# Will this change to a Trainium2 kernel pass its check?

The kernel runs 3 model parts in a row (pythia1b, helium, granmoe) on the 8 cores of one Trainium2 chip. It is written with Tile and Bass and kept as a source tree under src/, which a build step joins into one file. The check builds it, runs it in the instruction-level simulator with the race detector on, and compares the outputs with a reference. The source before the change passes.

## The change

~~~diff
--- a/src/common/arena.py
+++ b/src/common/arena.py
@@ -3,7 +3,7 @@
 from concourse import mybir
 BF16, F32 = mybir.dt.bfloat16, mybir.dt.float32
 WIDTH = {BF16: 2, F32: 4}
-PHASES = ("front", "qkv", "attend", "up", "down_b", "down_a", "fold", "gate_up", "hdown", "decode", "final")
+PHASES = ("front", "v", "qk", "attend", "up", "down_b", "down_a", "fold", "gate_up", "hdown", "decode", "final")
 ZONES = {"const": (0, 7168), "w1": (7168, 61440), "w2": (68608, 32768), "w3": (101376, 40960), "act": (142336, 70400)}
 TOTAL = 212736
 BANKS = 8
--- a/src/common/consts.py
+++ b/src/common/consts.py
@@ -15,18 +15,17 @@
 ]
 def diagonal(k, ap, shift, value):
     return k.pool.affine_select(out=ap, in_=ap, pattern=[[-1, ap.shape[-1]]], base=-shift, channel_multiplier=1, compare_op=OPS.not_equal, fill=value)
-def identity(k):
-    k.settle("pool", k.pool.memset(k.a["ident"], 0.0))
-    k.ident_made = k.done("pool", diagonal(k, k.a["ident"], 0, 1.0))
-def rest(k):
+def emit(k):
     pool, a = k.pool, k.a
+    k.settle("pool", pool.memset(a["ident"], 0.0))
+    diagonal(k, a["ident"], 0, 1.0)
     pool.memset(a["eps_ln"], EPS_LN)
     pool.memset(a["eps"], EPS)
     pool.memset(a["ones"], 1.0)
-    pool.memset(a["turn"], 0.0)
     k.settle("pool", pool.memset(a["causal"], 0.0))
+    causal = a["causal"]
+    pool.affine_select(out=causal, in_=causal, pattern=[[-1, P]], base=0, channel_multiplier=1, compare_op=OPS.is_ge, fill=MASKED)
+    k.settle("pool", pool.memset(a["turn"], 0.0))
     k.settle("pool", diagonal(k, a["turn"], 32, -1.0))
-    diagonal(k, a["turn"], -32, 1.0)
-    causal = pool.affine_select(out=a["causal"], in_=a["causal"], pattern=[[-1, P]], base=0, channel_multiplier=1, compare_op=OPS.is_ge, fill=MASKED)
-    k.consts_made = k.done("pool", causal)
+    k.settle("pool", diagonal(k, a["turn"], -32, 1.0))
 
--- a/src/common/norms.py
+++ b/src/common/norms.py
@@ -9,9 +9,9 @@
 def inverse_root(k, out, total, width, eps):
     k.settle("act", k.act.activation(out, total, ACT.Ln, bias=eps, scale=1.0 / width))
     return k.done("act", k.act.activation(out, out, ACT.Exp, scale=-0.5))
-def row_moments_on_act(k, sums, rows, junk):
-    width = rows.shape[-1]
+def mean_on_act(k, sums, rows, junk):
     k.settle("act", k.act.activation(junk, rows, ACT.Identity, accum_out=sums[:, 0:1]))
-    k.settle("act", k.act.mul(sums[:, 1:2], sums[:, 0:1], -1.0 / width))
+    k.settle("act", k.act.mul(sums[:, 1:2], sums[:, 0:1], -1.0 / rows.shape[-1]))
+def squares_on_act(k, sums, rows, junk):
     return k.done("act", k.act.activation(junk, rows, ACT.Square, bias=sums[:, 1:2], accum_out=sums[:, 2:3]))
 
--- a/src/common/vectors.py
+++ b/src/common/vectors.py
@@ -7,7 +7,7 @@
     parts = (("pythia1b_g_a", GAIN_A), ("pythia1b_b_a", BIAS_A), ("pythia1b_g_m", GAIN_M), ("pythia1b_b_m", BIAS_M), ("helium_g_m", GAIN_H), ("granmoe_g_a", GAIN_G))
     for n, (name, column) in enumerate(parts):
         v = k.ins[name].rearrange("(r c) -> r c", c=OWN)
-        (k.act if n < 4 else k.pool).dma_start(out=rows[column // 2 : column // 2 + v.shape[0], :], in_=v)
+        k.act.dma_start(out=rows[column // 2 : column // 2 + v.shape[0], :], in_=v)
     for n, name in enumerate(("cos", "sin")):
         k.pool.dma_start(out=k.a["trig_raw"][:, :, n, :], in_=k.ins["pythia1b_" + name].rearrange("(n p) e -> p n e", p=P))
     raw = k.a["bias_raw"]
@@ -23,7 +23,6 @@
 def spread_gains(k):
     k.bank(3)
     out = k.a.bf16(3, P, 2, 44)
-    k.hold(k.pe, k.ident_made)
     for j in range(2):
         rows = k.a["vec_rows"].rearrange("r (q j) -> r j q", j=2)[:, j, :]
         last = k.pe.transpose(out[:, j, :], rows, k.a["ident"][:44, :44])
--- a/src/granmoe/config.py
+++ b/src/granmoe/config.py
@@ -4,6 +4,8 @@
 CHUNKS = 3
 ROWS = 112
 NEW = 96
+LANES = 4
+LANE_ROWS = 80
 HEAD = 64
 TURNED = 32
 TILES = 8
--- a/src/granmoe/decode.py
+++ b/src/granmoe/decode.py
@@ -2,7 +2,7 @@
 from src.common.kit import ACT, ALU
 from src.helium.mlp import roots
 from src.common.shapes import CORES, P
-from src.granmoe.config import CHUNKS, NEW, PADDED, PAIRS, ROWS, SCORE_SCALE, SEQS, TILES, WIDTH
+from src.granmoe.config import CHUNKS, NEW, PADDED, PAIRS, PAST, ROWS, SCORE_SCALE, SEQS, TILES, WIDTH
 def by_group(ap):
     return ap.rearrange("p g (r a) -> p r a g", a=2)
 def clear(k):
@@ -34,14 +34,14 @@
     k.dve.tensor_tensor(k.a["g_q"], by_group(out[:, 0:2, :]), mask, ALU.mult)
     key = out[:, 2, :].rearrange("p (r a) -> p r a", a=2)
     k.dve.tensor_tensor(k.a["g_ktmp"], key, mask[:, :, :, 0], ALU.mult)
-    k.dve.tensor_tensor(k.a["keys_t"][:, :, 2, NEW], k.a["g_ktmp"][:, :, 0], k.a["g_ktmp"][:, :, 1], ALU.add)
+    k.dve.tensor_tensor(k.a["keys_t"][:, :, PAST], k.a["g_ktmp"][:, :, 0], k.a["g_ktmp"][:, :, 1], ALU.add)
     k.dve.tensor_tensor(k.a["g_v"], out[:, 3, :], k.a["g_root"], ALU.mult)
 def scores(k):
     out = k.a.f32(3, ROWS, CHUNKS, 48)
     for pair in range(PAIRS):
         q = k.a["g_q"][:, pair, :, :].rearrange("p a g -> p (a g)")
         for chunk in range(CHUNKS):
-            k.pe.matmul(out[:, chunk, 4 * pair : 4 * pair + 4], k.a["keys_t"][:, pair, chunk, :], q, start=True, stop=True)
+            k.pe.matmul(out[:, chunk, 4 * pair : 4 * pair + 4], k.a["keys_t"][:, pair, ROWS * chunk : ROWS * (chunk + 1)], q, start=True, stop=True)
     top = k.a["g_top"]
     k.dve.tensor_reduce(top[:, 0, :], out.rearrange("p l n -> p n l"), axis=mybir.AxisListType.X, op=ALU.max)
     k.pool.partition_all_reduce(top[:, 1, :], top[:, 0, :], ROWS, bass_isa.ReduceOp.max)
--- a/src/granmoe/load.py
+++ b/src/granmoe/load.py
@@ -1,11 +1,14 @@
 from src.common.shapes import P
-from src.granmoe.config import CHUNKS, HEAD, PAST, ROWS
-def cache(k, name):
-    past, loads = k.ins["granmoe_" + name][:, 0], []
+from src.granmoe.config import CHUNKS, HEAD, LANES, PAST, ROWS
+def keys(k):
+    past = k.ins["granmoe_k_past"][:, 0].rearrange("b (p l) e -> p b (l e)", l=LANES)
+    return [("k_past", k.a["k_past"], past)]
+def values(k):
+    past, loads = k.ins["granmoe_v_past"][:, 0], []
     for c in range(CHUNKS):
         rows = min(ROWS, PAST - c * ROWS)
-        out = k.a[name][:rows, c, :].rearrange("p (b e) -> p b e", e=HEAD)
-        loads.append((f"{name}{c}", out, past[:, c * ROWS : c * ROWS + rows, :].rearrange("b p e -> p b e")))
+        out = k.a["v_past"][:rows, c, :].rearrange("p (b e) -> p b e", e=HEAD)
+        loads.append((f"v_past{c}", out, past[:, c * ROWS : c * ROWS + rows, :].rearrange("b p e -> p b e")))
     return loads
 def projections(k):
     loads = []
--- a/src/granmoe/plan.py
+++ b/src/granmoe/plan.py
@@ -1,16 +1,16 @@
 from src.common.arena import BF16, F32
 from src.common.shapes import P
-from src.granmoe.config import CHUNKS, HEAD, NEW, PADDED, PAIRS, ROWS, SEQS, TILES
+from src.granmoe.config import CHUNKS, HEAD, LANE_ROWS, LANES, NEW, PADDED, PAIRS, ROWS, SEQS, TILES
 SMALL = 8192
 BUFFERS = [
-    ("k_past", "act", 0, (ROWS, CHUNKS, SEQS * HEAD), BF16, "front", "front"),
+    ("k_past", "act", 0, (LANE_ROWS, SEQS, LANES * HEAD), BF16, "front", "v"),
     ("v_past", "w3", 16384, (ROWS, CHUNKS, SEQS * HEAD), BF16, "gate_up", "decode"),
     ("g_wq", "act", 27648, (P, TILES, 2 * HEAD), BF16, "front", "attend"),
     ("g_wk", "act", 29696, (P, TILES, HEAD), BF16, "front", "attend"),
     ("g_wv", "act", 30720, (P, TILES, HEAD), BF16, "front", "attend"),
     ("f_tmp", "act", 31744, (P, 2, TILES * 2 * HEAD), F32, "front", "attend"),
     ("g_wo", "w2", 28160, (P, 2, 1024), BF16, "gate_up", "final"),
-    ("keys_t", "act", 49152, (P, PAIRS, CHUNKS, ROWS), BF16, "front", "decode"),
+    ("keys_t", "act", 49152, (P, PAIRS, CHUNKS * ROWS), BF16, "front", "decode"),
     ("f_q", "act", 57216, (P, TILES, 2, 2 * HEAD), BF16, "front", "decode"),
     ("f_k", "act", 61312, (P, TILES, 2 * HEAD), BF16, "front", "decode"),
     ("f_v", "act", 63360, (P, TILES, 2 * HEAD), BF16, "front", "decode"),
--- a/src/granmoe/prepare.py
+++ b/src/granmoe/prepare.py
@@ -1,6 +1,6 @@
 from src.common.kit import ALU
 from src.common.shapes import P
-from src.granmoe.config import CHUNKS, HEAD, NEW, PAIRS, ROWS, TILES
+from src.granmoe.config import CHUNKS, HEAD, LANE_ROWS, LANES, NEW, PAST, ROWS, TILES
 from src.pythia1b.plan import GAIN_G
 GROUP = 3
 def constants(k):
@@ -12,18 +12,22 @@
     k.settle("pool", k.pool.memset(pick[NEW : NEW + 1, :], 1.0))
 def transpose_keys(k, group, bank):
     k.bank(bank)
-    out = k.a.bf16(bank, P, GROUP, CHUNKS, ROWS)
+    k.hold(k.pe, k.loaded["k_past"])
+    out = k.a.bf16(bank, P, GROUP, LANES, LANE_ROWS)
     for g in range(GROUP):
-        pair = group * GROUP + g
-        for c in range(CHUNKS):
-            k.hold(k.pe, k.loaded[f"k_past{c}"])
-            keys = k.a["k_past"][:, c, P * pair : P * (pair + 1)]
-            rows = ROWS if c < CHUNKS - 1 else NEW
-            last = k.pe.transpose(out[:, g, c, :rows], keys[:rows], k.a["ident"][:rows, :rows])
-        last = k.pe.transpose(out[:, g, c, NEW:], keys[: ROWS - NEW], k.a["ident"][: ROWS - NEW, : ROWS - NEW])
+        for lane in range(LANES):
+            for parity in range(2):
+                b = 2 * (group * GROUP + g) + parity
+                keys = k.a["k_past"][:, b, HEAD * lane : HEAD * (lane + 1)]
+                half = out[HEAD * parity : HEAD * (parity + 1), g, lane, :]
+                last = k.pe.transpose(half, keys, k.a["ident"][:LANE_ROWS, :LANE_ROWS])
     k.hold(k.act, k.done("pe", last))
-    pairs = slice(group * GROUP, (group + 1) * GROUP)
-    k.release(bank, k.done("act", k.act.copy(k.a["keys_t"][:, pairs, :, :], out)))
+    pairs = k.a["keys_t"][:, group * GROUP : (group + 1) * GROUP, :PAST]
+    k.keys_made = k.done("act", k.act.copy(pairs.rearrange("p g (s l) -> p g l s", l=LANES), out))
+    k.release(bank, k.keys_made)
+def repeat_keys(k):
+    k.hold(k.pool, k.keys_made)
+    k.done("pool", k.pool.tensor_copy(k.a["keys_t"][:, :, PAST:], k.a["keys_t"][:, :, : CHUNKS * ROWS - PAST]))
 def _turned(k, w, heads, out):
     cos, sin = k.a["g_trig"][:, 0, :], k.a["g_trig"][:, 1, :]
     size = TILES * heads * HEAD
--- a/src/pythia1b/norm.py
+++ b/src/pythia1b/norm.py
@@ -1,5 +1,5 @@
 from src.common.kit import ACT, ALU
-from src.common.norms import inverse_root, row_moments, row_moments_on_act
+from src.common.norms import inverse_root, mean_on_act, row_moments, squares_on_act
 def shift_and_scale(k, n, mark):
     x, s = k.a["x"][:, n, :], k.a["norm_scale"][:, n, :]
     k.hold(k.dve, mark)
@@ -17,12 +17,12 @@
     k.hold(k.dve, k.loaded["x0"])
     first = row_moments(k, stats[:, 0, :, :], moments[:, 0, :], x[:, 0, :])
     sums, scale = k.a["act_sums"], k.a["norm_scale"]
-    k.hold(k.act, k.loaded["x1"], k.consts_made)
+    k.hold(k.act, k.loaded["x1"])
     ready = [None] * 3
-    middle = row_moments_on_act(k, sums, x[:, 1, :], k.a["junk"])
+    mean_on_act(k, sums, x[:, 1, :], k.a["junk"])
     k.hold(k.act, first)
     root0 = root_of(k, 0)
-    k.hold(k.act, middle)
+    k.hold(k.act, squares_on_act(k, sums, x[:, 1, :], k.a["junk"]))
     root1 = inverse_root(k, scale[:, 1, 0:1], sums[:, 2:3], 2048, k.a["eps_ln"])
     k.hold(k.act, root1)
     shift1 = k.done("act", k.act.activation(scale[:, 1, 1:2], sums[:, 1:2], ACT.Identity, scale=scale[:, 1, 0:1]))
--- a/src/pythia1b/plan.py
+++ b/src/pythia1b/plan.py
@@ -2,24 +2,24 @@
 from src.common.shapes import HALF, OWN, P, T, TILES
 BUFFERS = [
     ("x", "w1", 0, (P, 3, 2048), BF16, "front", "front"),
-    ("w_v", "w1", 12288, (P, 8, 512), BF16, "front", "qkv"),
-    ("w_q", "w1", 20480, (P, 8, 512), BF16, "front", "qkv"),
-    ("w_k", "w1", 28672, (P, 8, 512), BF16, "front", "qkv"),
-    ("h_a", "w1", 36864, (P, TILES, T), BF16, "front", "qkv"),
+    ("w_v", "w1", 12288, (P, 8, 512), BF16, "front", "v"),
+    ("w_q", "w1", 20480, (P, 8, 512), BF16, "front", "qk"),
+    ("w_k", "w1", 28672, (P, 8, 512), BF16, "front", "qk"),
+    ("h_a", "w1", 36864, (P, TILES, T), BF16, "front", "qk"),
     ("h_m", "w1", 49152, (P, TILES, T), BF16, "front", "up"),
     ("w_up", "w2", 0, (P, 8, 2048), BF16, "front", "up"),
     ("w_o", "w3", 0, (P, 2, 2048), BF16, "front", "down_a"),
     ("w_down", "w3", 8192, (P, 8, 2048), BF16, "front", "down_a"),
     ("hid", "act", 0, (P, 8, T), BF16, "attend", "down_a"),
-    ("q_t", "act", 6144, (P, 2, T), BF16, "qkv", "attend"),
-    ("k_t", "act", 7680, (P, 2, T), BF16, "qkv", "attend"),
-    ("junk", "act", 9216, (P, 2048), BF16, "front", "front"),
-    ("v_r", "act", 9216, (P, 3, OWN), BF16, "qkv", "attend"),
-    ("probs", "act", 10752, (P, 3, T), BF16, "attend", "attend"),
-    ("probs_t", "act", 13056, (P, 3, T), BF16, "attend", "attend"),
+    ("q_t", "act", 6144, (P, 2, T), BF16, "qk", "attend"),
+    ("k_t", "act", 7680, (P, 2, T), BF16, "qk", "attend"),
+    ("junk", "act", 12288, (P, 2048), BF16, "front", "front"),
+    ("v_r", "act", 13824, (P, 3, OWN), BF16, "v", "attend"),
+    ("probs", "act", 11520, (P, 3, T), BF16, "attend", "attend"),
+    ("probs_t", "act", 9216, (P, 3, T), BF16, "attend", "attend"),
     ("mix_t", "act", 15360, (P, 2, T), BF16, "attend", "down_a"),
     ("rope_tab", "act", 16896, (64, 2, T), BF16, "front", "attend"),
-    ("rope_tmp", "act", 18432, (64, 2, T), F32, "qkv", "attend"),
+    ("rope_tmp", "act", 18432, (64, 2, T), F32, "qk", "attend"),
     ("send_b", "act", 21504, (P, TILES, HALF), BF16, "down_b", "fold"),
     ("recv_b", "act", 27648, (P, 8, 2 * HALF), BF16, "up", "fold"),
     ("send_a", "act", 6144, (P, TILES, HALF), BF16, "down_a", "gate_up"),
--- a/src/pythia1b/prompt.py
+++ b/src/pythia1b/prompt.py
@@ -1,40 +1,49 @@
-from src.common import consts, vectors
+from src.common import vectors
+from src.common.shapes import P
 from src.granmoe import load as g_load
 from src.granmoe import prepare
 from src.pythia1b import attend, load, mlp, norm, project, rope, spread
 UP_BANKS = (0, 1, 2, 3, 0, 1, 2, 3)
+def warm(k, count, bank=0):
+    for _ in range(count):
+        k.pe.matmul(k.a.f32(bank, P, P), k.a["ident"], k.a["ones"], start=True, stop=True)
 def front(k):
     k.h_a_ready, k.h_m_ready, k.turned = [None] * 16, [None] * 16, []
-    consts.identity(k)
-    consts.rest(k)
-    prepare.constants(k)
-    vectors.widen_biases(k)
     k.stream.feed(load.prompt(k))
-    k.stream.feed(g_load.cache(k, "k_past"))
+    k.stream.feed(g_load.keys(k))
     k.stream.feed(load.projections(k))
     k.stream.feed(g_load.projections(k))
     k.stream.feed(load.mlp(k))
+    vectors.widen_biases(k)
+    k.act.preload_act_table_set("natural_log_exp_and_others")
     vectors.spread_gains(k)
     rope.tables(k)
     norm.emit(k)
-    for group in range(4):
-        prepare.transpose_keys(k, group, group % 2)
+    warm(k, 24)
 def projections(k):
     filled = {}
     for n in range(3):
-        for pair in range(6):
+        for pair in range(4):
             filled[pair] = spread.transpose(k, n, pair)
-    for pair in range(6):
+        if n == 0:
+            warm(k, 16)
+        if n < 2:
+            prepare.transpose_keys(k, n, 4 + n)
+    for pair in range(4):
         spread.evacuate(k, pair, filled[pair])
-    for d in range(4):
-        project.values(k, d)
-    for pair in (6, 7):
-        for n in range(3):
-            filled[pair] = spread.transpose(k, n, pair)
-        spread.evacuate(k, pair, filled[pair])
-    for d in range(4, 16):
+    for step in range(4):
+        for d in (2 * step, 2 * step + 1):
+            project.values(k, d)
+        if step % 2:
+            for pair in (step + 3, step + 4):
+                for n in range(3):
+                    filled[pair] = spread.transpose(k, n, pair)
+                spread.evacuate(k, pair, filled[pair])
+    for d in range(8, 16):
         last = project.values(k, d)
     project.evacuate_values(k, last)
+    for group in (2, 3):
+        prepare.transpose_keys(k, group, 2 + group)
     for d in range(16):
         last = project.channels(k, "w_q", d, 2)
     q = project.evacuate_channels(k, "q_t", 2, last)
@@ -57,6 +66,10 @@
     scored = [attend.scores(k, n, banks[n]) for n in range(3)]
     powers = [attend.softmax(k, n, banks[n], scored[n]) for n in range(3)]
     divided = [attend.divide(k, n, powers[n]) for n in range(3)]
+    k.act.preload_act_table_set("gelu_apprx_tanh_and_others")
+    k.hold(k.pool, divided[-1])
+    prepare.fold_weights(k)
+    prepare.repeat_keys(k)
     filled.append(mlp.up(k, 2, 2))
     for f in range(3):
         mlp.gelu(k, f, UP_BANKS[f], filled[f])
--- a/src/pythia1b/rope.py
+++ b/src/pythia1b/rope.py
@@ -4,7 +4,6 @@
 def tables(k):
     k.bank(2)
     out = k.a.bf16(2, 64, 2, T)
-    k.hold(k.pe, k.ident_made)
     for n in range(ROWS):
         for which in range(2):
             for half in range(2):
@@ -15,7 +14,7 @@
     k.release(2, k.tables_made)
 def swap(k, name, bank, ready):
     k.bank(bank)
-    k.hold(k.pe, ready, k.consts_made)
+    k.hold(k.pe, ready)
     return k.done("pe", k.pe.matmul(k.a.f32(bank, 64, T), k.a["turn"], k.a[name][0:64, 0, :], start=True, stop=True))
 def turn(k, name, bank, swapped):
     tab, tmp, v = k.a["rope_tab"], k.a["rope_tmp"], k.a[name][0:64, 0, :]
--- a/src/pythia1b/spread.py
+++ b/src/pythia1b/spread.py
@@ -1,7 +1,7 @@
 from src.common.kit import ALU
 from src.common.shapes import P, T
 from src.pythia1b.plan import BIAS_A, BIAS_M, GAIN_A, GAIN_M
-BANK = (6, 7, 2, 3, 4, 5, 6, 7)
+BANK = (6, 7, 2, 3, 6, 7, 2, 3)
 def transpose(k, n, pair):
     k.hold(k.pe, k.normed[n])
     if n == 0:
--- a/src/schedule.py
+++ b/src/schedule.py
@@ -1,4 +1,4 @@
-from src.common import vectors
+from src.common import consts, vectors
 from src.granmoe import decode, prepare
 from src.granmoe import finish as g_finish
 from src.granmoe import load as g_load
@@ -7,12 +7,14 @@
 from src.helium import mlp as h_mlp
 from src.pythia1b import finish, old_mlp, prompt
 def run(k):
+    with k.open("constants"):
+        consts.emit(k)
+        prepare.constants(k)
     vectors.load(k)
     with k.open("prompt") as section:
         prompt.front(k)
         ks = prompt.projections(k)
         k.stream.feed(h_load.gate_or_up(k, "w_gate", "w_gate"), k.now("pe"))
-        prepare.fold_weights(k)
         prompt.attention_and_up(k, ks)
         k.stream.feed(h_load.gate_or_up(k, "w_up", "h_up"), k.up_done)
         prompt.down_second_half(k)
@@ -29,7 +31,7 @@
     finish.fold(k, 1, k.a["recv_b"], k.a["own_b"], 0)
     finish.squares(k, k.a["own_b"])
     finish.hand_over(k)
-    for name, out, in_ in g_load.cache(k, "v_past"):
+    for name, out, in_ in g_load.values(k):
         k.sp.dma_start(out=out, in_=in_)
     finish.store(k, 1, "b", 2)
     h_mlp.root(k)
~~~

## Review

The diff reshapes k_past at act offset 0, moves junk, v_r, probs and probs_t in the act zone and splits the phase qkv into v and qk in PHASES of src/common/arena.py. From that hunk: how does the arena place buffers, use phases, and check overlaps?

~~~text
$ cat -n src/common/arena.py | sed -n '1,75p'
1	import math
2	from contextlib import contextmanager
3	from concourse import mybir
4	BF16, F32 = mybir.dt.bfloat16, mybir.dt.float32
5	WIDTH = {BF16: 2, F32: 4}
6	PHASES = ("front", "qkv", "attend", "up", "down_b", "down_a", "fold", "gate_up", "hdown", "decode", "final")
7	ZONES = {"const": (0, 7168), "w1": (7168, 61440), "w2": (68608, 32768), "w3": (101376, 40960), "act": (142336, 70400)}
8	TOTAL = 212736
9	BANKS = 8
10	class Buffer:
11	    def __init__(self, name, zone, offset, shape, dtype, first, last):
12	        self.name, self.shape, self.dtype = name, shape, dtype
13	        self.bytes = math.prod(shape[1:]) * WIDTH[dtype]
14	        self.start = ZONES[zone][0] + offset
15	        self.span = range(PHASES.index(first), PHASES.index(last) + 1)
16	        assert offset % 32 == 0 and offset + self.bytes <= ZONES[zone][1], f"{name}: does not fit its zone"
17	    def clashes(self, other):
18	        bytes_meet = self.start < other.start + other.bytes and other.start < self.start + self.bytes
19	        return bytes_meet and self.span.start < other.span.stop and other.span.start < self.span.stop
20	class Arena:
21	    def __init__(self, nc, base, banks, plans):
22	        self.nc, self.base, self.bank = nc, base, banks
23	        self.buffers = {}
24	        for plan in plans:
25	            for row in plan:
26	                new = Buffer(*row)
27	                assert new.name not in self.buffers, f"{new.name}: placed twice"
28	                for old in self.buffers.values():
29	                    assert not new.clashes(old), f"{new.name} and {old.name} share bytes in one phase"
30	                self.buffers[new.name] = new
31	        self.tensors, self.touched = {}, set()
32	    def __getitem__(self, name):
33	        self.touched.add(name)
34	        return self.whole(name)
35	    def whole(self, name):
36	        if name.startswith("bank"):
37	            return self.bank[int(name[4:])][:, :]
38	        if name not in self.tensors:
39	            b = self.buffers[name]
40	            self.tensors[name] = self.nc.alloc_sbuf_tensor_at(name, list(b.shape), b.dtype, offset=self.base + b.start)
41	        return self.tensors[name][tuple(slice(None) for _ in self.buffers[name].shape)]
42	    def f32(self, bank, parts, *dims):
43	        self.touched.add(f"bank{bank}")
44	        flat = self.bank[bank][:parts, : math.prod(dims)]
45	        return _shaped(flat, dims)
46	    def bf16(self, bank, parts, *dims):
47	        self.touched.add(f"bank{bank}")
48	        n = math.prod(dims)
49	        flat = self.bank[bank][:parts, : (n + 1) // 2].bitcast(BF16)
50	        return _shaped(flat[:, :n], dims)
51	def _shaped(flat, dims):
52	    if len(dims) == 1:
53	        return flat
54	    names = "abcd"[: len(dims)]
55	    pattern = f"p ({' '.join(names)}) -> p {' '.join(names)}"
56	    return flat.rearrange(pattern, **dict(zip(names[1:], dims[1:])))
57	@contextmanager
58	def open_arena(nc, plans):
59	    from contextlib import ExitStack
60	    with ExitStack() as stack:
61	        base = -(-nc.sbuf_base // 32) * 32
62	        stack.enter_context(nc.sbuf_tensor("arena_slab", [128, TOTAL // 4], F32))
63	        banks = [stack.enter_context(nc.psum_tensor(f"bank{b}", [128, 512], F32)) for b in range(BANKS)]
64	        yield Arena(nc, base, banks, plans)
~~~

The lines show that placement asserts byte clashes only between buffers whose phase spans overlap, and that phase names go through PHASES.index. From the removed name qkv and the changed names: which lines of src/ still use qkv, consts_made, ident_made, keys_t, k_past, or define hold, done, settle, bank, release and open?

~~~text
$ grep -rnE 'qkv|consts_made|ident_made|keys_made|"keys_t"|k_past|def (hold|done|settle|bank|release|open|now|feed)|"(front|attend)", "(front|attend|v|qk)"' src
src/main.py:17:        "granmoe_k_past": HEADS, "granmoe_v_past": HEADS,
src/common/kit.py:18:    def open(self, name):
src/common/kit.py:20:    def hold(self, engine, *marks):
src/common/kit.py:22:    def done(self, engine, inst):
src/common/kit.py:24:    def settle(self, engine, inst):
src/common/kit.py:28:    def now(self, engine):
src/common/kit.py:31:    def bank(self, number):
src/common/kit.py:34:    def release(self, number, *marks):
src/common/arena.py:6:PHASES = ("front", "qkv", "attend", "up", "down_b", "down_a", "fold", "gate_up", "hdown", "decode", "final")
src/common/arena.py:58:def open_arena(nc, plans):
src/common/stream.py:16:    def feed(self, loads, *after):
src/common/order.py:47:def hold(k, engine, marks):
src/common/consts.py:20:    k.ident_made = k.done("pool", diagonal(k, k.a["ident"], 0, 1.0))
src/common/consts.py:31:    k.consts_made = k.done("pool", causal)
src/common/vectors.py:26:    k.hold(k.pe, k.ident_made)
src/pythia1b/norm.py:20:    k.hold(k.act, k.loaded["x1"], k.consts_made)
src/pythia1b/rope.py:7:    k.hold(k.pe, k.ident_made)
src/pythia1b/rope.py:18:    k.hold(k.pe, ready, k.consts_made)
src/pythia1b/plan.py:4:    ("x", "w1", 0, (P, 3, 2048), BF16, "front", "front"),
src/pythia1b/plan.py:5:    ("w_v", "w1", 12288, (P, 8, 512), BF16, "front", "qkv"),
src/pythia1b/plan.py:6:    ("w_q", "w1", 20480, (P, 8, 512), BF16, "front", "qkv"),
src/pythia1b/plan.py:7:    ("w_k", "w1", 28672, (P, 8, 512), BF16, "front", "qkv"),
src/pythia1b/plan.py:8:    ("h_a", "w1", 36864, (P, TILES, T), BF16, "front", "qkv"),
src/pythia1b/plan.py:14:    ("q_t", "act", 6144, (P, 2, T), BF16, "qkv", "attend"),
src/pythia1b/plan.py:15:    ("k_t", "act", 7680, (P, 2, T), BF16, "qkv", "attend"),
src/pythia1b/plan.py:16:    ("junk", "act", 9216, (P, 2048), BF16, "front", "front"),
src/pythia1b/plan.py:17:    ("v_r", "act", 9216, (P, 3, OWN), BF16, "qkv", "attend"),
src/pythia1b/plan.py:18:    ("probs", "act", 10752, (P, 3, T), BF16, "attend", "attend"),
src/pythia1b/plan.py:19:    ("probs_t", "act", 13056, (P, 3, T), BF16, "attend", "attend"),
src/pythia1b/plan.py:21:    ("rope_tab", "act", 16896, (64, 2, T), BF16, "front", "attend"),
src/pythia1b/plan.py:22:    ("rope_tmp", "act", 18432, (64, 2, T), F32, "qkv", "attend"),
src/pythia1b/plan.py:37:    ("vec_rows", "const", 352, (44, OWN), BF16, "front", "front"),
src/pythia1b/plan.py:40:    ("stats", "const", 1024, (P, 3, 4, 6), F32, "front", "front"),
src/pythia1b/plan.py:41:    ("moments", "const", 1312, (P, 3, 2), F32, "front", "front"),
src/pythia1b/plan.py:42:    ("norm_scale", "const", 1344, (P, 3, 2), F32, "front", "front"),
src/pythia1b/plan.py:43:    ("act_sums", "const", 1376, (P, 4), F32, "front", "front"),
src/pythia1b/plan.py:44:    ("row_max", "const", 1408, (P, 3, 2), F32, "front", "attend"),
src/pythia1b/plan.py:45:    ("row_sum", "const", 1440, (P, 3, 2), F32, "front", "attend"),
src/pythia1b/plan.py:46:    ("trig_raw", "const", 1472, (P, 3, 2, 32), BF16, "front", "front"),
src/pythia1b/prompt.py:13:    k.stream.feed(g_load.cache(k, "k_past"))
(51 lines in all)
~~~

The result shows the phase qkv in src/ only in rows that the diff rewrites plus PHASES, and hold, done, settle, bank and open defined in src/common/kit.py with hold in order.py. From those definitions: what do open, settle, done, bank and release order, and does open place a barrier?

~~~text
$ cat -n src/common/kit.py | sed -n '1,60p'
1	from concourse import mybir
2	from src.common.order import ENGINES, Bank, Count, Section, hold
3	from src.common.stream import Stream
4	ALU = mybir.AluOpType
5	ACT = mybir.ActivationFunctionType
6	class Kit:
7	    def __init__(self, tc, arena, ins, outs):
8	        self.tc, self.nc, self.a, self.ins, self.outs = tc, tc.nc, arena, ins, outs
9	        self.pe, self.act, self.dve = tc.nc.tensor, tc.nc.scalar, tc.nc.vector
10	        self.pool, self.sp = tc.nc.gpsimd, tc.nc.sync
11	        self.counts = {name: Count(tc, "count_" + name) for name in ENGINES}
12	        self.banks = [Bank(b) for b in range(8)]
13	        self.section, self.seen = None, {}
14	        self.stream = Stream(self)
15	        self.loaded = {}
16	    def all_counts(self):
17	        return [*self.counts.values(), *self.stream.slots]
18	    def open(self, name):
19	        return Section(self, name)
20	    def hold(self, engine, *marks):
21	        hold(self, engine, marks)
22	    def done(self, engine, inst):
23	        return self.counts[engine].mark(inst)
24	    def settle(self, engine, inst):
25	        mark = self.done(engine, inst)
26	        self.hold(getattr(self, engine), mark)
27	        return mark
28	    def now(self, engine):
29	        count = self.counts[engine]
30	        return (count.sem, count.value)
31	    def bank(self, number):
32	        self.hold(self.pe, *self.banks[number].free)
33	        self.banks[number].free = ()
34	    def release(self, number, *marks):
35	        self.banks[number].free += marks
~~~

The same grep showed hold at line 47 of src/common/order.py. In this file: how are marks counted and waited for?

~~~text
$ cat -n src/common/order.py | sed -n '1,75p'
1	ENGINES = ("pe", "act", "dve", "pool")
2	class Count:
3	    def __init__(self, tc, name, step=1):
4	        self.sem, self.step, self.value = tc.alloc_semaphore(name), step, 0
5	    def mark(self, inst):
6	        inst.then_inc(self.sem, self.step)
7	        self.value += self.step
8	        return (self.sem, self.value)
9	class Bank:
10	    def __init__(self, number):
11	        self.number, self.free = number, ()
12	class Section:
13	    def __init__(self, k, name):
14	        self.k, self.name, self.finished = k, name, {}
15	    def finish(self, names, *marks):
16	        for name in names.split():
17	            self.finished[name] = marks
18	    def __enter__(self):
19	        k = self.k
20	        assert k.section is None
21	        k.section, k.seen = self, {}
22	        for count in k.all_counts():
23	            count.value = 0
24	        for bank in k.banks:
25	            bank.free = ()
26	        k.a.touched.clear()
27	        self.done = {}
28	        self.critical = k.tc.tile_critical(name=self.name, done=self.done)
29	        self.critical.__enter__()
30	        return self
31	    def __exit__(self, kind, value, trace):
32	        k = self.k
33	        if kind is None:
34	            self.list_done()
35	        k.section = None
36	        return self.critical.__exit__(kind, value, trace)
37	    def list_done(self):
38	        k = self.k
39	        ends = [(c.sem, c.value) for c in k.counts.values() if c.value]
40	        lists = {(c.sem, c.value): [] for c in k.all_counts() if c.value}
41	        free = {f"bank{b.number}": b.free for b in k.banks}
42	        for name in sorted(k.a.touched):
43	            marks = self.finished.get(name) or free.get(name) or ends
44	            for mark in marks:
45	                lists.setdefault(mark, []).append(k.a.whole(name))
46	        self.done.update(lists)
47	def hold(k, engine, marks):
48	    for mark in marks:
49	        if mark is None:
50	            continue
51	        sem, value = mark
52	        key = (id(engine), id(sem))
53	        if k.seen.get(key, 0) < value:
54	            engine.wait_ge(sem, value)
55	            k.seen[key] = value
~~~

order.py lines 19 to 46 show that a section resets values and hands Tile a done map of touched buffers; neither file shows a barrier at entry. From tile_critical at order.py line 28: where do the libraries define its dependencies at entry and what done means?

~~~text
$ grep -rnE 'tile_critical|class .*Critical|critical.*done|done.*critical' lib/concourse
(library or docs, not printed)
~~~

The order.py lines showed how section counts work but not which buffers each engine uses in the reordered front. From the prompt.py hunk of the diff: what is the whole old order of front, projections and attention_and_up?

~~~text
$ cat -n src/pythia1b/prompt.py | sed -n '1,80p'
1	from src.common import consts, vectors
2	from src.granmoe import load as g_load
3	from src.granmoe import prepare
4	from src.pythia1b import attend, load, mlp, norm, project, rope, spread
5	UP_BANKS = (0, 1, 2, 3, 0, 1, 2, 3)
6	def front(k):
7	    k.h_a_ready, k.h_m_ready, k.turned = [None] * 16, [None] * 16, []
8	    consts.identity(k)
9	    consts.rest(k)
10	    prepare.constants(k)
11	    vectors.widen_biases(k)
12	    k.stream.feed(load.prompt(k))
13	    k.stream.feed(g_load.cache(k, "k_past"))
14	    k.stream.feed(load.projections(k))
15	    k.stream.feed(g_load.projections(k))
16	    k.stream.feed(load.mlp(k))
17	    vectors.spread_gains(k)
18	    rope.tables(k)
19	    norm.emit(k)
20	    for group in range(4):
21	        prepare.transpose_keys(k, group, group % 2)
22	def projections(k):
23	    filled = {}
24	    for n in range(3):
25	        for pair in range(6):
26	            filled[pair] = spread.transpose(k, n, pair)
27	    for pair in range(6):
28	        spread.evacuate(k, pair, filled[pair])
29	    for d in range(4):
30	        project.values(k, d)
31	    for pair in (6, 7):
32	        for n in range(3):
33	            filled[pair] = spread.transpose(k, n, pair)
34	        spread.evacuate(k, pair, filled[pair])
35	    for d in range(4, 16):
36	        last = project.values(k, d)
37	    project.evacuate_values(k, last)
38	    for d in range(16):
39	        last = project.channels(k, "w_q", d, 2)
40	    q = project.evacuate_channels(k, "q_t", 2, last)
41	    for d in range(16):
42	        spread.rescale(k, d)
43	    for d in range(16):
44	        last = project.channels(k, "w_k", d, 4)
45	        if d == 7:
46	            swapped = rope.swap(k, "q_t", 6, q[0])
47	            k.turned.append(rope.turn(k, "q_t", 6, swapped))
48	    ks = project.evacuate_channels(k, "k_t", 4, last)
49	    k.channels_made = (q[1], ks[1])
50	    return ks
51	def attention_and_up(k, ks):
52	    filled = [mlp.up(k, 0, 0)]
53	    swapped = rope.swap(k, "k_t", 7, ks[0])
54	    k.turned.append(rope.turn(k, "k_t", 7, swapped))
55	    filled.append(mlp.up(k, 1, 1))
56	    banks = (4, 5, 6)
57	    scored = [attend.scores(k, n, banks[n]) for n in range(3)]
58	    powers = [attend.softmax(k, n, banks[n], scored[n]) for n in range(3)]
59	    divided = [attend.divide(k, n, powers[n]) for n in range(3)]
60	    filled.append(mlp.up(k, 2, 2))
61	    for f in range(3):
62	        mlp.gelu(k, f, UP_BANKS[f], filled[f])
63	    copied = [attend.transpose(k, m, (7, 4, 5)[m], divided[-1]) for m in range(3)]
64	    filled.append(mlp.up(k, 3, 3))
65	    mlp.gelu(k, 3, 3, filled[3])
66	    for e in range(2):
67	        attend.mix(k, e, (6, 7)[e], copied[-1])
68	    for f in range(4, 8):
69	        filled.append(mlp.up(k, f, UP_BANKS[f]))
70	        mlp.gelu(k, f, UP_BANKS[f], filled[f])
71	    k.up_done = filled[-1]
72	def down_second_half(k):
73	    k.hold(k.pe, k.hid_ready, k.mixed)
74	    for d in range(16):
75	        bank = 4 + d % 4
76	        mlp.keep_part(k, d, "send_b", bank, mlp.down(k, d, 1, bank))
~~~

prompt.py shows the old order, with keys transposed in front and values between two evacuations. The library grep pointed to the tile_critical signature at lib/concourse/tile_rust.pyi line 849. From project.values and evacuate_values in the prompt.py hunk: which banks do values fill, and who waits when the new key transposes use banks 4 and 5?

~~~text
$ cat -n src/pythia1b/project.py | sed -n '1,50p'
1	from src.common.kit import ACT
2	from src.common.shapes import OWN, P, T, TILES
3	from src.pythia1b.config import ROWS
4	from src.pythia1b.plan import B_K, B_Q
5	def by_tile(weights):
6	    return weights.rearrange("p i (j c) -> p (i j) c", j=2)
7	def values(k, d):
8	    w = by_tile(k.a["w_v"])
9	    if d == 0:
10	        k.hold(k.pe, k.loaded["w_v"])
11	        k.bank(0)
12	        k.bank(1)
13	    k.hold(k.pe, k.h_a_ready[d])
14	    pair, single = k.a.f32(0, P, 2, OWN), k.a.f32(1, P, OWN)
15	    for n in range(ROWS):
16	        out = pair[:, n, :] if n < 2 else single
17	        last = k.pe.matmul(out, k.a["h_a"][:, d, n * P : (n + 1) * P], w[:, d, :], start=d == 0 and n != 1, stop=d == TILES - 1, skip_group_check=True)
18	    return last
19	def evacuate_values(k, last):
20	    k.hold(k.act, k.done("pe", last))
21	    k.act.copy(k.a["v_r"][:, 0:2, :], k.a.f32(0, P, 2, OWN))
22	    k.v_ready = k.done("act", k.act.copy(k.a["v_r"][:, 2, :], k.a.f32(1, P, OWN)))
23	    k.release(0, k.v_ready)
24	    k.release(1, k.v_ready)
25	def channels(k, name, d, bank):
26	    w = by_tile(k.a[name])
27	    if d == 0:
28	        k.hold(k.pe, k.loaded[name])
29	    for e in range(2):
30	        if d == 0:
31	            k.bank(bank + e)
32	        last = k.pe.matmul(k.a.f32(bank + e, P, T), w[:, d, e * P : (e + 1) * P], k.a["h_a"][:, d, :], start=d == 0, stop=d == TILES - 1)
33	    return last
34	def evacuate_channels(k, name, bank, last):
35	    k.hold(k.act, k.done("pe", last), k.biases_made)
36	    column = B_Q if name == "q_t" else B_K
37	    marks = []
38	    for e in range(2):
39	        bias = k.a["bias"][:, column + e : column + e + 1]
40	        marks.append(k.done("act", k.act.activation(k.a[name][:, e, :], k.a.f32(bank + e, P, T), ACT.Identity, bias=bias, scale=1.0)))
41	        k.release(bank + e, marks[-1])
42	    return marks
~~~

src/common/kit.py shows marks as bank guards, and prompt.py the old order of pairs. From the BANK hunk of spread.py, where pairs 4 to 7 now share banks 6, 7, 2, 3: how do transpose and evacuate wait for banks and release them?

~~~text
$ cat -n src/pythia1b/spread.py | sed -n '1,60p'
1	from src.common.kit import ALU
2	from src.common.shapes import P, T
3	from src.pythia1b.plan import BIAS_A, BIAS_M, GAIN_A, GAIN_M
4	BANK = (6, 7, 2, 3, 4, 5, 6, 7)
5	def transpose(k, n, pair):
6	    k.hold(k.pe, k.normed[n])
7	    if n == 0:
8	        k.bank(BANK[pair])
9	    out = k.a.bf16(BANK[pair], P, 2, T)
10	    x = k.a["x"][:, n, :].rearrange("p (i q j) -> p i j q", i=8, j=2)
11	    for j in range(2):
12	        last = k.pe.transpose(out[:, j, n * P : (n + 1) * P], x[:, pair, j, :], k.a["ident"])
13	    return k.done("pe", last)
14	def evacuate(k, pair, filled):
15	    raw, h = k.a["h_m"][:, 2 * pair : 2 * pair + 2, :], k.a["h_a"]
16	    out = k.a.bf16(BANK[pair], P, 2, T)
17	    if pair % 2:
18	        k.hold(k.dve, filled)
19	        copied = k.done("dve", k.dve.tensor_copy(raw, out))
20	    else:
21	        k.hold(k.act, filled)
22	        copied = k.done("act", k.act.copy(raw, out))
23	    k.release(BANK[pair], copied)
24	    k.hold(k.dve, copied, k.gains_made)
25	    g = k.a["gains"]
26	    for j in range(2):
27	        d = 2 * pair + j
28	        last = k.dve.tensor_scalar(h[:, d, :], k.a["h_m"][:, d, :], g[:, GAIN_A + d : GAIN_A + d + 1], g[:, BIAS_A + d : BIAS_A + d + 1], ALU.mult, ALU.add)
29	        k.h_a_ready[d] = k.done("dve", last)
30	def rescale(k, d):
31	    h, g = k.a["h_m"][:, d, :], k.a["gains"]
32	    k.hold(k.dve, k.h_a_ready[d])
33	    last = k.dve.tensor_scalar(h, h, g[:, GAIN_M + d : GAIN_M + d + 1], g[:, BIAS_M + d : BIAS_M + d + 1], ALU.mult, ALU.add)
34	    k.h_m_ready[d] = k.done("dve", last)
~~~

The source lines so far do not show what entry waits for. From the new constants section in src/schedule.py: what does the tile_critical declaration in lib/concourse/tile_rust.pyi say of entry waits and of done?

~~~text
$ cat -n lib/concourse/tile_rust.pyi | sed -n '845,924p'
(library or docs, not printed)
~~~

project.py showed values in banks 0 and 1, and the diff puts the key transposes in 4 and 5, each guarded by bank and release; the stub does not explain tile_critical entry. Open hazards: remote writes to recv_b at 27648 against the later fold_weights, the shape of ones in warm, marks after fold_weights. From recv_b and ones in the diff: who signals and writes, and what shapes hold?

~~~text
$ grep -rnE 'recv_b|remote|peer|\("(ident|ones|eps|eps_ln|turn|causal|pick|g_[a-z]+|f_[a-z]+)", "|\.finish\(|HALF =|SEQS =|PAIRS =|CHUNKS =|preload_act|k\.open|"ones"|fold_weights|PAST =|OWN =|folded' src
src/schedule.py:11:    with k.open("prompt") as section:
src/schedule.py:15:        prepare.fold_weights(k)
src/schedule.py:20:            section.finish(name, *(k.loaded[f"{name}{i}"] for i in range(4)))
src/schedule.py:29:    finish.fold(k, 1, k.a["recv_b"], k.a["own_b"], 0)
src/common/consts.py:9:    ("ident", "const", 1856, (P, P), BF16, "front", "final"),
src/common/consts.py:10:    ("ones", "const", 2112, (P, P), BF16, "front", "final"),
src/common/consts.py:11:    ("causal", "const", 2368, (P, P), BF16, "front", "final"),
src/common/consts.py:12:    ("turn", "const", 2624, (64, 64), BF16, "front", "final"),
src/common/consts.py:13:    ("eps", "const", 2752, (P, 1), F32, "front", "final"),
src/common/consts.py:14:    ("eps_ln", "const", 2784, (P, 1), F32, "front", "final"),
src/common/consts.py:25:    pool.memset(a["ones"], 1.0)
src/common/exchange.py:5:        total = cc.remote_dma_broadcast_einops(recv, send, remote_sem=arrived, **pattern)
src/common/shapes.py:5:HALF = 192
src/common/shapes.py:8:OWN = 256
src/pythia1b/plan.py:24:    ("recv_b", "act", 27648, (P, 8, 2 * HALF), BF16, "up", "fold"),
src/granmoe/config.py:1:SEQS = 24
src/granmoe/config.py:2:PAIRS = 12
src/granmoe/config.py:3:PAST = 320
src/granmoe/config.py:4:CHUNKS = 3
src/granmoe/plan.py:8:    ("g_wq", "act", 27648, (P, TILES, 2 * HEAD), BF16, "front", "attend"),
src/granmoe/plan.py:9:    ("g_wk", "act", 29696, (P, TILES, HEAD), BF16, "front", "attend"),
src/granmoe/plan.py:10:    ("g_wv", "act", 30720, (P, TILES, HEAD), BF16, "front", "attend"),
src/granmoe/plan.py:11:    ("f_tmp", "act", 31744, (P, 2, TILES * 2 * HEAD), F32, "front", "attend"),
src/granmoe/plan.py:12:    ("g_wo", "w2", 28160, (P, 2, 1024), BF16, "gate_up", "final"),
src/granmoe/plan.py:14:    ("f_q", "act", 57216, (P, TILES, 2, 2 * HEAD), BF16, "front", "decode"),
src/granmoe/plan.py:15:    ("f_k", "act", 61312, (P, TILES, 2 * HEAD), BF16, "front", "decode"),
src/granmoe/plan.py:16:    ("f_v", "act", 63360, (P, TILES, 2 * HEAD), BF16, "front", "decode"),
src/granmoe/plan.py:18:    ("g_trig", "const", 3264, (P, 2, 32), BF16, "front", "final"),
src/granmoe/plan.py:21:    ("g_x", "w1", SMALL, (P, TILES, PADDED), BF16, "hdown", "decode"),
src/granmoe/plan.py:22:    ("g_sq", "w1", SMALL + 512, (P, TILES, SEQS), BF16, "hdown", "decode"),
src/granmoe/plan.py:23:    ("g_root", "w1", SMALL + 896, (P, SEQS), F32, "hdown", "decode"),
src/granmoe/plan.py:24:    ("g_mask", "w1", SMALL + 992, (P, PAIRS, 2, 2), F32, "hdown", "decode"),
src/granmoe/plan.py:25:    ("g_q", "w1", SMALL + 1184, (P, PAIRS, 2, 2), BF16, "hdown", "decode"),
src/granmoe/plan.py:26:    ("g_ktmp", "w1", SMALL + 1280, (P, PAIRS, 2), F32, "hdown", "decode"),
src/granmoe/plan.py:27:    ("g_v", "w1", SMALL + 1376, (P, SEQS), F32, "hdown", "decode"),
src/granmoe/plan.py:28:    ("g_top", "w1", SMALL + 1472, (ROWS, 2, 48), F32, "hdown", "decode"),
src/granmoe/plan.py:29:    ("g_diff", "w1", SMALL + 1856, (ROWS, CHUNKS, 48), F32, "hdown", "decode"),
src/granmoe/plan.py:30:    ("g_p", "w1", SMALL + 2432, (ROWS, CHUNKS, 48), BF16, "hdown", "decode"),
src/granmoe/plan.py:31:    ("g_tmp", "w1", SMALL + 2720, (P, 3, 48), F32, "hdown", "decode"),
src/granmoe/plan.py:32:    ("g_mix", "w1", SMALL + 3296, (P, 16, 2, 2), BF16, "hdown", "decode"),
(47 lines in all)
~~~

The previous lines left open which marks guard fold_weights. From the prepare.py hunk and the moved calls prepare.constants and prepare.fold_weights: what do they read and write, on which engine, with which waits, and can constants run before vectors.load?

~~~text
$ cat -n src/granmoe/prepare.py | sed -n '1,70p'
1	from src.common.kit import ALU
2	from src.common.shapes import P
3	from src.granmoe.config import CHUNKS, HEAD, NEW, PAIRS, ROWS, TILES
4	from src.pythia1b.plan import GAIN_G
5	GROUP = 3
6	def constants(k):
7	    parity, pick = k.a["parity"], k.a["pick_new"]
8	    k.settle("pool", k.pool.memset(parity, 0.0))
9	    k.settle("pool", k.pool.memset(parity[0:64, :, 0, :], 1.0))
10	    k.settle("pool", k.pool.memset(parity[64:128, :, 1, :], 1.0))
11	    k.settle("pool", k.pool.memset(pick, 0.0))
12	    k.settle("pool", k.pool.memset(pick[NEW : NEW + 1, :], 1.0))
13	def transpose_keys(k, group, bank):
14	    k.bank(bank)
15	    out = k.a.bf16(bank, P, GROUP, CHUNKS, ROWS)
16	    for g in range(GROUP):
17	        pair = group * GROUP + g
18	        for c in range(CHUNKS):
19	            k.hold(k.pe, k.loaded[f"k_past{c}"])
20	            keys = k.a["k_past"][:, c, P * pair : P * (pair + 1)]
21	            rows = ROWS if c < CHUNKS - 1 else NEW
22	            last = k.pe.transpose(out[:, g, c, :rows], keys[:rows], k.a["ident"][:rows, :rows])
23	        last = k.pe.transpose(out[:, g, c, NEW:], keys[: ROWS - NEW], k.a["ident"][: ROWS - NEW, : ROWS - NEW])
24	    k.hold(k.act, k.done("pe", last))
25	    pairs = slice(group * GROUP, (group + 1) * GROUP)
26	    k.release(bank, k.done("act", k.act.copy(k.a["keys_t"][:, pairs, :, :], out)))
27	def _turned(k, w, heads, out):
28	    cos, sin = k.a["g_trig"][:, 0, :], k.a["g_trig"][:, 1, :]
29	    size = TILES * heads * HEAD
30	    shape = [P, TILES * heads * 2, 32]
31	    wide = w.rearrange("p d (n e) -> p (d n) e", e=32)
32	    by_cos, by_sin = (k.a["f_tmp"][:, n, :size].rearrange("p (n e) -> p n e", e=32) for n in range(2))
33	    k.pool.tensor_tensor(by_cos, wide, cos.unsqueeze(1).broadcast_to(shape), ALU.mult)
34	    k.settle("pool", k.pool.tensor_tensor(by_sin, wide, sin.unsqueeze(1).broadcast_to(shape), ALU.mult))
35	    c, s = (x.rearrange("p (n h) e -> p n h e", h=2) for x in (by_cos, by_sin))
36	    k.pool.tensor_tensor(c[:, :, 0, :], c[:, :, 0, :], s[:, :, 1, :], ALU.subtract)
37	    k.settle("pool", k.pool.tensor_tensor(c[:, :, 1, :], c[:, :, 1, :], s[:, :, 0, :], ALU.add))
38	    turned = k.a["f_tmp"][:, 0, :size].rearrange("p (d m) -> p d m", d=TILES)
39	    for n in range(heads):
40	        last = _gained(k, turned[:, :, n * HEAD : (n + 1) * HEAD], out[n])
41	    k.hold(k.pool, last)
42	def _gained(k, w, out):
43	    gain = k.a["gains"][:, GAIN_G : GAIN_G + TILES].unsqueeze(2).broadcast_to([P, TILES, HEAD])
44	    for copy in range(2):
45	        last = k.pool.tensor_tensor(out[:, :, copy * HEAD : (copy + 1) * HEAD], w, gain, ALU.mult)
46	    return k.done("pool", last)
47	def fold_weights(k):
48	    k.hold(k.pool, k.gains_made, k.loaded["g_wq"], k.loaded["g_wk"], k.loaded["g_wv"])
49	    _turned(k, k.a["g_wq"], 2, [k.a["f_q"][:, :, n, :] for n in range(2)])
50	    _turned(k, k.a["g_wk"], 1, [k.a["f_k"]])
51	    _gained(k, k.a["g_wv"], k.a["f_v"])
~~~

prepare.py answered: constants needs no load, and fold_weights waits for gains and three loads on Pool. The grep showed ones as (P, P) but no guard of the remote write to recv_b, which stays open. From the new section in schedule.py and value = 0 in order.py: does a Tile section's semaphore return to zero?

~~~text
$ grep -rnE 'tile_critical|critical section|done=|[Ss]emaphores?.*(zero|clear|reset)|(zero|clear|reset).*semaphore' docs
(library or docs, not printed)
~~~

docs/trainium-docs/programming-models/02-tile.md lines 135 to 161 answered: values under done count from the section's entry, so two sections can share count_pool. The lines did not show which remote handshake guards recv_b, nor the partition rule for PE outputs at 64; both stay open. Does the changed kernel pass with these risks weighed?

## Verdict

1. The change gives constants their own section, drops ident_made and consts_made, transposes four-lane keys later, remaps banks and moves fold_weights. 2. Constants: the marks ordered readers before. Now order.py 37-46 lists every touched tile at the final Pool count, and the Tile page counts values from section entry; closed. 3. Act bytes: k_past takes 24*4*64*2 = 12288 bytes and ends at 12288; v_r starts at 13824, and q_t starts in qk after v. arena.py 17-29 accepts this. project.py 35 makes Act wait for the last w_q matmul on PE, traced after the k_past transposes; closed. 4. Banks: values stay in 0 and 1, keys use 4 and 5, pairs 4 to 7 reuse 6, 7, 2, 3 after release (spread.py 7-8, 23). The producers of each wait are traced earlier; no cycle found. Warm writes bank 0 on PE before values starts it (project.py 17). 5. Key layout: token 4*p + lane lands at that column; repeat_keys fills the 336-320 = 16 columns left, after keys_made. 6. Weightiest open risk: recv_b at 27648 holds 8*2*192*2 = 6144 bytes over g_wq and f_tmp, which fold_weights now uses later. The handshake was not read; it likely follows the section and its final Pool count. 7. PE output at partition 64 and the Act table preloads are also open, likely legal. Outcome: passes.

Forecast: passes.

## The check

~~~text
tile_stack_pythia1b_helium_granmoe.py: 35 modules, 1151 lines
Relative error of output 0 in the simulator: 4.124e-03
Relative error of output 1 in the simulator: 4.885e-03
Relative error of output 2 in the simulator: 4.920e-03
1 passed
~~~

## What the pass rests on

The check passed; the handshake on recv_b stays unread. From the step that puts groups 2 and 3 of transpose_keys before w_q, whose evacuation writes q_t over k_past bytes: what are the exact lines of the changed prompt.py between evacuate_values and the q_t evacuation?

~~~text
$ cat -n src/pythia1b/prompt.py | sed -n '24,62p'
24	    filled = {}
25	    for n in range(3):
26	        for pair in range(4):
27	            filled[pair] = spread.transpose(k, n, pair)
28	        if n == 0:
29	            warm(k, 16)
30	        if n < 2:
31	            prepare.transpose_keys(k, n, 4 + n)
32	    for pair in range(4):
33	        spread.evacuate(k, pair, filled[pair])
34	    for step in range(4):
35	        for d in (2 * step, 2 * step + 1):
36	            project.values(k, d)
37	        if step % 2:
38	            for pair in (step + 3, step + 4):
39	                for n in range(3):
40	                    filled[pair] = spread.transpose(k, n, pair)
41	                spread.evacuate(k, pair, filled[pair])
42	    for d in range(8, 16):
43	        last = project.values(k, d)
44	    project.evacuate_values(k, last)
45	    for group in (2, 3):
46	        prepare.transpose_keys(k, group, 2 + group)
47	    for d in range(16):
48	        last = project.channels(k, "w_q", d, 2)
49	    q = project.evacuate_channels(k, "q_t", 2, last)
50	    for d in range(16):
51	        spread.rescale(k, d)
52	    for d in range(16):
53	        last = project.channels(k, "w_k", d, 4)
54	        if d == 7:
55	            swapped = rope.swap(k, "q_t", 6, q[0])
56	            k.turned.append(rope.turn(k, "q_t", 6, swapped))
57	    ks = project.evacuate_channels(k, "k_t", 4, last)
58	    k.channels_made = (q[1], ks[1])
59	    return ks
60	def attention_and_up(k, ks):
61	    filled = [mlp.up(k, 0, 0)]
62	    swapped = rope.swap(k, "k_t", 7, ks[0])
~~~

The lines showed transpose_keys groups 2 and 3 at 45 and 46, before the w_q matmuls and the q_t evacuation at 47 to 49. This patch moves only those two calls behind line 49. Does the check still pass when the k_past reads come after the Act write of q_t?

k_past spans act bytes 0 to 12288 in phases front to v, and q_t and k_t begin at 6144 and 7680 in phase qk. The arena compares phase names, not the traced order. The safety rests on PE reading sequences 12 to 23 (bytes 6144 to 12288) before the last w_q matmul, whose mark Act awaits before it writes q_t. With groups 2 and 3 traced after that evacuation, Act does not wait for those reads, so the same bytes are read and written with no order.

~~~diff
--- a/src/pythia1b/prompt.py
+++ b/src/pythia1b/prompt.py
@@ -42,11 +42,11 @@
     for d in range(8, 16):
         last = project.values(k, d)
     project.evacuate_values(k, last)
-    for group in (2, 3):
-        prepare.transpose_keys(k, group, 2 + group)
     for d in range(16):
         last = project.channels(k, "w_q", d, 2)
     q = project.evacuate_channels(k, "q_t", 2, last)
+    for group in (2, 3):
+        prepare.transpose_keys(k, group, 2 + group)
     for d in range(16):
         spread.rescale(k, d)
     for d in range(16):
~~~

A data race: the race detector likely reports a RaceCondition between the PE transposes of k_past and the Act write of q_t at act offset 6144. The build likely accepts the patch.

~~~text
tile_stack_pythia1b_helium_granmoe.py: 35 modules, 1151 lines
E   concourse.bass_interp.WorkerRaceCondition: Worker process crashed during simulation: 1 (exit code 1), 2 (exit code 1), 3 (exit code 1), 4 (exit code 1), 5 (exit code 1), 6 (exit code 1), 7 (exit code 1), 8 (exit code 1)
E   Worker 1 raised bass_rust.RaceCondition: Single-core race (core 0)
E   WRITE(timed_kernel/q_t_574) without proper synchronization with prior op READ(timed_kernel/k_past_168) which is PE instruction #231, but this WRITE is only synchronized with PE instructions through #230.
E   Prior Instruction I-577 :  PE Matmult out=[dt.bfloat16@bank4_set:[[1024, 64], [1, 80]]] in=[dt.bfloat16@timed_kernel/ident_96_set:[[128, 80], [1, 80]], dt.bfloat16@timed_kernel/k_past_168_set+3072:[[6144, 80], [1, 64]]] start_tensor_calc=True stop_tensor_calc=True is_transpose=True tile_size=(128, 64) tile_position=(0, 0)  layer=timed_kernel
E   Current Instruction I-575 : ACT Activation wait:S[count_pool]>=12 out=[dt.bfloat16@timed_kernel/q_t_574_set:[[768, 128], [1, 384]]] in=[dt.float32@bank2_set:[[512, 128], [1, 384]], dt.float32@timed_kernel/bias_205_set:[[20, 128], [1, 1]], 1, 0] func=ActivationFunctionType.Identity  update:S[count_act]++1 layer=timed_kernel
E   Prior READ AP: PhysicalAccessPattern(ap=[[6144, 80], [1, 64]], offset=3072, dtype=dt.bfloat16, dynamic_ap_info=None, memref='timed_kernel/k_past_168', memsetref='timed_kernel/k_past_168_set', shape_register=None, bass_ap=None)
E   Current WRITE AP: PhysicalAccessPattern(ap=[[768, 128], [1, 384]], offset=0, dtype=dt.bfloat16, dynamic_ap_info=None, memref='timed_kernel/q_t_574', memsetref='timed_kernel/q_t_574_set', shape_register=None, bass_ap=None)
E   Shadow view of prior READ:498
E   Shadow view of current WRITE:515
E   Prior Instruction Traceback:
E     File "test_sim_stack_pythia1b_helium_granmoe.py", line 1161, in test_tile_stack_pythia1b_helium_granmoe
E       _rtest()
E     File "test_sim_stack_pythia1b_helium_granmoe.py", line 867, in test_tile_stack_pythia1b_helium_granmoe
E       _ret = tile_stack_pythia1b_helium_granmoe_kernel(tc, ins, outs)
E     File "src/main.py:23, in tile_stack_pythia1b_helium_granmoe_kernel
E       schedule__run(k)
E     File "src/schedule.py:16, in schedule__run
E       ks = pythia1b_prompt__projections(k)
E     File "src/pythia1b/prompt.py:49, in pythia1b_prompt__projections
E       granmoe_prepare__transpose_keys(k, group, 2 + group)
E     File "src/granmoe/prepare.py:23, in granmoe_prepare__transpose_keys
E       last = k.pe.transpose(half, keys, k.a["ident"][:granmoe_config__LANE_ROWS, :granmoe_config__LANE_ROWS])
E   Current Instruction Traceback:
E     File "test_sim_stack_pythia1b_helium_granmoe.py", line 1161, in test_tile_stack_pythia1b_helium_granmoe
E       _rtest()
E     File "test_sim_stack_pythia1b_helium_granmoe.py", line 867, in test_tile_stack_pythia1b_helium_granmoe
E       _ret = tile_stack_pythia1b_helium_granmoe_kernel(tc, ins, outs)
E     File "src/main.py:23, in tile_stack_pythia1b_helium_granmoe_kernel
E       schedule__run(k)
E     File "src/schedule.py:16, in schedule__run
E       ks = pythia1b_prompt__projections(k)
E     File "src/pythia1b/prompt.py:47, in pythia1b_prompt__projections
E       q = pythia1b_project__evacuate_channels(k, "q_t", 2, last)
E     File "src/pythia1b/project.py:40, in pythia1b_project__evacuate_channels
E       marks.append(k.done("act", k.act.activation(k.a[name][:, e, :], k.a.f32(bank + e, common_shapes__P, common_shapes__T), common_kit__ACT.Identity, bias=bias, scale=1.0)))
E   caused by RuntimeError: in instruction I-575: OpDebugInfo(OpDebugInfoData { op_name: None, tensorizer_id: None, filename: Some("tile_stack_pythia1b_helium_granmoe.py"), lineno: Some(761), bass_funcname: Some("pythia1b_project__evacuate_channels"), kernel_name: Some("test_tile_stack_pythia1b_helium_granmoe:timed_kernel"), 
E   (The other workers' errors are in this exception's `raised`, and on stderr.)
1 failed
~~~

## Why

In src/granmoe/plan.py the changed k_past fills act bytes 0 to 12288, and q_t in src/pythia1b/plan.py starts at 6144. In the changed src/pythia1b/prompt.py, groups 2 and 3 of transpose_keys stand before the w_q matmuls. evacuate_channels marks the last of these on count_pe, and Act waits for that mark before it writes q_t. With both groups traced after that evacuation, the run ended in a RaceCondition: the q_t write was synchronized only through PE instruction 230, while instruction 231 read k_past. That bears out this order alone; the runs do not isolate the constants section, the bank reuse or the later fold_weights. Before the change and in the version that passed, the k_past reads were traced before the PE mark that the q_t write awaits; with groups 2 and 3 behind it, the kernel raced.

Read before the verdict: src/common/arena.py:1-75, src/common/kit.py:1-60, src/common/order.py:1-75, src/pythia1b/prompt.py:1-80, src/pythia1b/project.py:1-50, src/pythia1b/spread.py:1-60, lib/concourse/tile_rust.pyi:845-924, src/granmoe/prepare.py:1-70.
